# Will this change to a Trainium2 kernel pass its check?

The kernel runs 3 model parts in a row (siglip, confl, internlm) on the 8 cores of one Trainium2 chip. It is written with Tile and Bass and kept as a source tree under src/, which a build step joins into one file. The check builds it, runs it in the instruction-level simulator with the race detector on, and compares the outputs with a reference. The source before the change passes.

## The change

~~~diff
--- a/src/common/plan.py
+++ b/src/common/plan.py
@@ -39,8 +39,9 @@
                 ("csq", F, 128, 2, 4), ("ctot", F, 128, 2, 4), ("cstall", F, 128, 8, 8), ("cn", BF, 128, 4, 128))
     yield chain(68288, 70336, ("inverse", BF, 128, 3, 128))
     yield chain(67776, 86272, ("it1", F, 128, 256), ("it2", F, 128, 128), ("rot", F, 128, 128), ("prod", F, 128, 256), ("vT", BF, 128, 128),
-                ("vN", BF, 128, 128), ("qI", BF, 128, 128, 2), ("sT", F, 128, 256), ("im", F, 128, 4), ("isum", F, 128, 8),
-                ("iP", F, 128, 2, 128), ("iPb", BF, 128, 2, 128), ("idiag", BF, 128, 2, 128), ("iPT", BF, 128, 128, 2), ("mixI", BF, 128, 2, 128), ("y2o", BF, 128, 256))
+                ("vN", BF, 128, 128), ("qI", BF, 128, 128, 2), ("sT", F, 128, 256), ("im", F, 128, 6), ("isum", F, 128, 10),
+                ("iP", F, 128, 2, 128), ("iPb", BF, 128, 2, 128), ("idiag", BF, 128, 2, 128), ("iPT", BF, 128, 128, 2), ("mixI", BF, 128, 2, 128), ("y2o", BF, 128, 256),
+                ("rms1", F, 128, 1), ("rms", F, 128, 1), ("rscale", F, 128, 1))
 def weights():
     yield chain(86272, 94464, ("normS", BF, 128, 2, 288), ("normL", BF, 128, 10, 256))
     yield chain(94880, 128480, ("sw_qkv", BF, 128, 3, 9, 144), ("sw_o", BF, 128, 2, 1152), ("sw_up", BF, 128, 9, 538), ("sw_down", BF, 128, 5, 1152))
--- a/src/common/sems.py
+++ b/src/common/sems.py
@@ -3,10 +3,10 @@
 vec_in1 vec_in2 vec_in3 qk_pe qk_dve qk_act v_pe
 v_act v_dve res_pe h1_act h1_dve vec_in cst_dve vec_pe vec_dve rot_pe rot_dve
 rot_act tab_pe tab_dve norm_in row_in glu_pe glu_act glu_dve cv_pe cv_dve cv_tr
-cv_act sent sent0 norm_in2 y2_pe y2_act kt_pe kt_act il_pe il_dve il_act il_sq fold_dve il_fold
+cv_act sent sent0 il_rms norm_in2 y2_pe y2_act kt_pe kt_act il_pe il_dve il_act il_sq fold_dve il_fold
 fold_pe fold_w fold_k hand_pe y_dve""".split()
 HALVES = ["own_pe", "own_dve", "own_act", "res_in"]
-REMOTE = ["gat0", "gat1", "sct00", "sct01", "sct10", "sct11", "conv", "yout0", "yout1", "yout2", "last", "free", "hello"]
+REMOTE = ["gat0", "gat1", "sct00", "sct01", "sct10", "sct11", "conv", "yout0", "yout1", "yout2", "last", "free", "hello", "rms"]
 class Sems:
     def __init__(self, tc):
         for n in LOCAL:
--- a/src/internlm/mix.py
+++ b/src/internlm/mix.py
@@ -1,4 +1,4 @@
-from src.common import exchange, outputs
+from src.common import exchange, mlp, outputs
 from src.common.exchange import ARRIVE
 from src.common.warm import warm
 from src.internlm import plan
@@ -6,10 +6,12 @@
 BANKS = (7, 4)
 OUT = 0
 def residual(nc, a, s):
-    nc.tensor.wait_ge(s.il_dve, 1)
-    nc.tensor.matmul(a.f32(6, 256), a["perm"][:, :], a["y1_1"][:, :], start=True, stop=True).then_inc(s.y2_pe, 1)
+    mlp.free(nc, s, 2)
+    nc.tensor.wait_ge(s.y_dve, 3)
+    nc.tensor.matmul(a.f32(2, 256), a["perm"][:, :], a["y1_1"][:, :], start=True, stop=True).then_inc(s.y2_pe, 1)
     nc.scalar.wait_ge(s.y2_pe, 1)
-    nc.scalar.copy(a["y2"][:, :], a.f32(6, 256)).then_inc(s.y2_act, 1)
+    nc.scalar.copy(a["y2"][:, :], a.f32(2, 256)).then_inc(s.y2_act, 1)
+    s.pieces[2] = (s.y2_act, 1)
 def columns(a):
     return a["recv1"][:, 0:1, 0:256]
 def scatter(nc, a, s):
--- a/src/internlm/scores.py
+++ b/src/internlm/scores.py
@@ -1,4 +1,6 @@
 from concourse import mybir
+from src.common import mlp
+from src.common.exchange import ARRIVE
 from src.internlm.config import B, SCALE
 ALU = mybir.AluOpType
 ACT = mybir.ActivationFunctionType
@@ -7,6 +9,8 @@
 def cached(nc, a, s, hook):
     t, ps = nc.tensor, a.f32(2, 256)
     out = ps.rearrange("p (g b) -> p b g", g=2)
+    for bank in (2, 3):
+        mlp.free(nc, s, bank)
     t.wait_ge(s.il_dve, 2)
     for b in range(B):
         if b == LATE:
@@ -31,17 +35,22 @@
     return a.bank[1][:, 256:258]
 def softmax(nc, a, s, gap):
     v, sc = a.f32(3, 256).rearrange("p (g s) -> p g s", g=2), nc.scalar
-    d, m, sn, t = nc.vector, a["im"], fresh(a), a["isum"]
+    d, m, t, r, scale = nc.vector, a["im"], a["isum"], a["rms"][:, 0:1], a["rscale"][:, 0:1]
+    sn = m[:, 4:6]
+    d.wait_ge(s.rms, ARRIVE)
+    d.tensor_scalar(scale, r, SCALE, None, ALU.mult)
+    d.wait_ge(s.il_pe, 5)
+    d.tensor_scalar(sn, fresh(a), r, None, ALU.mult)
     d.wait_ge(s.il_pe, 8)
     d.tensor_reduce(m[:, 0:2], v, AX.X, ALU.max)
     d.drain()
     d.tensor_tensor(m[:, 0:2], m[:, 0:2], sn, ALU.max)
     d.drain()
-    d.tensor_scalar(m[:, 2:4], m[:, 0:2], -SCALE, None, ALU.mult).then_inc(s.il_dve, 1)
+    d.tensor_scalar(m[:, 2:4], m[:, 0:2], scale, -1.0, ALU.mult, ALU.mult).then_inc(s.il_dve, 1)
     sc.wait_ge(s.il_dve, 4)
     for g in range(2):
-        sc.activation(a["iP"][:, g, :], v[:, g, :], ACT.Exp, bias=m[:, 2 + g : 3 + g], scale=SCALE, accum_out=t[:, g : g + 1])
-        x = sc.activation(t[:, 2 + g : 3 + g], sn[:, g : g + 1], ACT.Exp, bias=m[:, 2 + g : 3 + g], scale=SCALE)
+        sc.activation(a["iP"][:, g, :], v[:, g, :], ACT.Exp, bias=m[:, 2 + g : 3 + g], scale=scale, accum_out=t[:, g : g + 1])
+        x = sc.activation(t[:, 2 + g : 3 + g], sn[:, g : g + 1], ACT.Exp, bias=m[:, 2 + g : 3 + g], scale=scale)
     x.then_inc(s.il_act, 1)
     gap()
     d.wait_ge(s.il_act, 4)
@@ -52,8 +61,10 @@
     for g in range(2):
         x = d.tensor_scalar(a["iPb"][:, g, :], a["iP"][:, g, :], t[:, 6 + g : 7 + g], None, ALU.mult)
     x.then_inc(s.il_dve, 1)
+    d.tensor_scalar(t[:, 8:10], t[:, 2:4], r, None, ALU.mult)
+    d.drain()
     for g in range(2):
-        d.tensor_scalar(a["idiag"][:, g, :], a["ident"][:, :], t[:, 2 + g : 3 + g], t[:, 6 + g : 7 + g], ALU.mult, ALU.mult)
+        d.tensor_scalar(a["idiag"][:, g, :], a["ident"][:, :], t[:, 8 + g : 9 + g], t[:, 6 + g : 7 + g], ALU.mult, ALU.mult)
     nc.tensor.wait_ge(s.il_dve, 5)
     pt = a.b16(4, 256)
     for g in range(2):
--- a/src/internlm/spread.py
+++ b/src/internlm/spread.py
@@ -4,24 +4,24 @@
 from src.internlm.config import EPS
 ALU = mybir.AluOpType
 BANK = 6
-def square(nc, a, s):
+def turn(nc, a, s):
     v, y, tmp = nc.vector, a["y1_1"][:, :], a["tmp1"][:, 0:256]
     v.drain()
+    v.transpose(a["hsend1"][:, 0:256].rearrange("p (c t) -> p c t", c=8), y.rearrange("p (q c) -> p c q", c=8)).then_inc(s.il_dve, 1)
     v.tensor_tensor_reduce(tmp, y, y, 1.0, 0.0, ALU.mult, ALU.add, a["mv"][:, 1, 0:1]).then_inc(s.il_sq, 1)
-def average(nc, a, s, own_done):
+def launch(nc, a, s):
+    nc.gpsimd.wait_ge(s.il_dve, 1)
+    exchange.gather(nc, s, a["hall1"][:, :, 0:256], a["hsend1"][:, 0:256], s.gat[1])
+    nc.gpsimd.wait_ge(s.il_rms, 1)
+    nc.gpsimd.remote_dma_broadcast_einops(a["rms"][:, :], a["rms1"][16:32, :], remote_sem=s.rms, local_sem=s.sent, repeat="R i f -> S (R i) f")
+def average(nc, a, s):
     nc.tensor.wait_ge(s.il_sq, 1)
-    nc.tensor.wait_ge(s.own_dve[1], own_done)
     nc.tensor.matmul(a.f32(BANK, 1), a["gsum"][:, :], a["mv"][:, 1, 0:1], start=True, stop=True).then_inc(s.il_pe, 1)
-def normalize(nc, a, s):
-    v, tot, xn = nc.vector, a["tot"][:, 1, :], a["xn1"][:, 0:256]
+def factor(nc, a, s):
+    v, tot = nc.vector, a["tot"][:, 1, :]
     v.wait_ge(s.il_pe, 1)
     v.tensor_scalar(tot[:, 1:2], a.f32(BANK, 1), -1.0 / 256, -EPS, ALU.mult, ALU.add)
     r = rsqrt1(v, tot[:, 1:2], a["nw"][:, 1, :])
     v.drain()
-    v.tensor_scalar(xn, a["y1_1"][:, :], r, None, ALU.mult)
-    v.drain()
-    v.transpose(a["hsend1"][:, 0:256].rearrange("p (c t) -> p c t", c=8), xn.rearrange("p (q c) -> p c q", c=8)).then_inc(s.il_dve, 1)
-def launch(nc, a, s):
-    nc.gpsimd.wait_ge(s.il_dve, 1)
-    exchange.gather(nc, s, a["hall1"][:, :, 0:256], a["hsend1"][:, 0:256], s.gat[1])
+    v.tensor_copy(a["rms1"][:, :], r).then_inc(s.il_rms, 1)
 
--- a/src/prologue.py
+++ b/src/prologue.py
@@ -4,7 +4,7 @@
 from src.internlm import plan as iplan
 from src.siglip import entry, qkv
 from src.siglip import plan as splan
-def first(nc, a, s, stream, ins, vs, vc, vt):
+def first(nc, a, s, stream, ins, vs, vc, vt, rows):
     pid = nc.scalar.partition_id()
     entry.load(nc, a, s, ins, pid)
     splan.vectors(vs, ins)
@@ -12,6 +12,7 @@
     splan.load(nc, a, stream, ins)
     consts.make(nc, a, s)
     exchange.prepare(nc, s)
+    cplan.norm_rows(nc, s, ins, rows)
     cplan.vectors(vc, vt, ins)
     iplan.vectors(vc, vt, ins)
     cplan.vectors_pid(vc, ins, pid)
@@ -28,11 +29,10 @@
     nc.scalar.wait_ge(s.vec_pe, 1)
     nc.scalar.copy(a["biasA"][:, :], ps[:, 0:9])
     nc.scalar.copy(a["gainA"][:, :], ps[:, 9:18]).then_inc(s.col_act, 1)
-def small(nc, a, s, stream, ins, rows):
+def small(nc, a, s, stream, ins):
     for eng in (nc.scalar, nc.gpsimd):
         eng.wait_ge(s.gat[1], ARRIVE)
     splan.load_norm(nc, a, s, ins)
-    cplan.norm_rows(nc, s, ins, rows)
     splan.load_rows(nc, a, stream, ins)
     cplan.load_rows(nc, a, stream, ins)
 def bulk(nc, a, s, stream, ins, rows, pid):
--- a/src/schedule.py
+++ b/src/schedule.py
@@ -119,12 +119,13 @@
     def last_norm():
         own.average(nc, a, s, 1, 5)
         chain.final(nc, a, s, 1, 5)
-        spread.square(nc, a, s)
-    def last_spread():
-        spread.average(nc, a, s, 13)
-        spread.normalize(nc, a, s)
+        spread.turn(nc, a, s)
+    def last_factor():
+        spread.average(nc, a, s)
+        spread.factor(nc, a, s)
     rest = []
-    down2(1, 0, {0: last_norm, 2: last_spread}, rest)
+    last_norm()
+    down2(1, 0, {2: last_factor}, rest)
     spread.launch(nc, a, s)
     key(7)
     mix.residual(nc, a, s)
@@ -140,11 +141,8 @@
     iqkv.rotate(nc, a, s)
     scores.cached(nc, a, s, lambda: (own.seed(nc, a, s, 0, 5, 256), own.total(nc, a, s, 0, 5, 256)))
     scores.softmax(nc, a, s, lambda: own.add(nc, a, s, 0, 5, 256, 0.5))
-    own.rows(nc, a, s, 0, own.place(a, 0, 5, 256))
     outputs.arrived(nc.scalar, s.yout1, 1)
     nc.scalar.nop().then_inc(s.fin1, 1)
-    own.average(nc, a, s, 0, 5)
-    chain.final(nc, a, s, 0, 5)
 def run(tc, ins, outs):
     nc = tc.nc
     ins = {n: t[(slice(None),) * len(t.shape)] for n, t in ins.items()}
@@ -158,22 +156,25 @@
     norms = nc.dram_tensor("norms", [10, 1024], BF)
     done = {(s.fin, 1): [full[0][:, :]], (s.fin1, 1): [full[2][:, :]], (s.fin3, 1): [full[1][:, :]], (s.fin2, 1): a.listed(None, range(8)) + [norms[:, :]]}
     with tc.tile_critical(name="layers", done=done):
-        pid = prologue.first(nc, a, s, stream, ins, vs, vc, vt)
+        pid = prologue.first(nc, a, s, stream, ins, vs, vc, vt, norms[:, :])
         start.run(nc, a, s, stream, a["vecS"][:, vs.col["b_q"] :], lambda: prologue.first_columns(nc, a, s, vs), lambda: prologue.columns(nc, a, s, vs, vt, vc),
-                  lambda: prologue.small(nc, a, s, stream, ins, norms[:, :]))
+                  lambda: prologue.small(nc, a, s, stream, ins))
         prologue.bulk(nc, a, s, stream, ins, norms[:, :], pid)
         blocks(nc, a, s, stream, vs, vc, full)
         tail(nc, a, s, full)
+        mix.values(nc, a, s, stream)
+        mix.gather(nc, a, s)
+        own.rows(nc, a, s, 0, own.place(a, 0, 5, 256))
+        own.average(nc, a, s, 0, 5)
+        chain.final(nc, a, s, 0, 5)
         nc.gpsimd.wait_ge(s.y_dve, 4)
         outputs.send(nc, s, s.yout2, (full[1], a["y1_0"][:, :], 0))
-        mix.values(nc, a, s, stream)
         outputs.arrived(nc.scalar, s.yout2, 1)
         nc.scalar.nop().then_inc(s.fin3, 1)
-        mix.gather(nc, a, s)
         mix.project(nc, a, s, stream, 7)
         outputs.arrived(nc.sync, s.yout0, 2)
         nc.sync.nop().then_inc(s.fin, 1)
-        nc.gpsimd.wait_ge(s.sent, 16 * (1 + 24 + 15 + 1))
+        nc.gpsimd.wait_ge(s.sent, 16 * (1 + 24 + 15 + 2))
         nc.gpsimd.wait_ge(s.sent0, outputs.ENGINES.bit_count() * 5)
         nc.gpsimd.wait_ge(s.hello, 16)
         outputs.arrived(nc.gpsimd, s.last, 1)
~~~

## Review

The change moves the InternLM normalization factor out of the gathered rows and into scores.py, and reorders tail work in src/schedule.py. Which banks does key name at the head of src/schedule.py?

~~~text
$ cat -n src/schedule.py | sed -n '1,60p'
1	from concourse import mybir
2	from src import prologue
3	from src.common import mlp, outputs, own, plan, vectors
4	from src.common.arena import Arena
5	from src.common.exchange import ARRIVE
6	from src.common.sems import Sems
7	from src.common.stream import Stream
8	from src.common.warm import table, warm
9	from src.confl import attn, chain, conv, ff, tables
10	from src.confl import plan as cplan
11	from src.confl import qkv as cqkv
12	from src.internlm import keys, mix, scores, spread
13	from src.internlm import qkv as iqkv
14	from src.siglip import attn as sattn
15	from src.siglip import chain as schain
16	from src.siglip import ff as sff
17	from src.siglip import start
18	ACT = mybir.ActivationFunctionType
19	BF = mybir.dt.bfloat16
20	def blocks(nc, a, s, stream, vs, vc, full):
21	    S, C = (lambda n: a["vecS"][:, vs.col[n] :]), (lambda n: a["vecC"][:, vc.col[n] :])
22	    C1 = lambda n: C(n)[:, 0:1]
23	    key = lambda c: keys.chunk(nc, a, s, stream, c, (4, 7))
24	    got = lambda h, k, factor, seeded=False: chain.collect(nc, a, s, h, k, factor, seeded)
25	    take = lambda h: chain.handover(nc, a, s, h, 1, 288)
26	    go = lambda h, k, n: chain.settle(nc, a, s, h, k, n)
27	    out = lambda h, k: own.launch(nc, a, s, h, k, 256)
28	    keep = lambda h, k: own.save(nc, a, s, h, k, 256)
29	    sattn.run(nc, a, s, stream)
30	    table(nc, a, ACT.Gelu_apprx_tanh, 0)
31	    warm(nc, a, 5, 4)
32	    schain.settle(nc, a, s, 0)
33	    own.launch(nc, a, s, 0, 0, 288)
34	    schain.collect(nc, a, s, 1)
35	    warm(nc, a, 4, 4)
36	    schain.settle(nc, a, s, 1)
37	    own.launch(nc, a, s, 1, 0, 288)
38	    warm(nc, a, 7, 4)
39	    up_bias = a["vecS"][:, vs.col["b_up"] : vs.col["b_up"] + 4], S("b_up_t")
40	    sff.up(nc, a, s, stream, 0, up_bias, {})
41	    tables.loaded(nc, s, stream)
42	    tables.expand(nc, a, s, stream, a["taps"])
43	    cqkv.clear(nc, a, s)
44	    sff.down(nc, a, s, stream, 0, {})
45	    sff.up(nc, a, s, stream, 1, up_bias, {3: lambda: take(0), 4: lambda: go(0, 1, 0)})
46	    sff.down(nc, a, s, stream, 1, {1: lambda: out(0, 1)})
47	    table(nc, a, ACT.Silu, 1)
48	    tables.turn(nc, a, s)
49	    warm(nc, a, 3, 4)
50	    up1 = lambda h, hooks: ff.up(nc, a, s, stream, h, "f1", 10 + 4 * h, 3, C("b_f1up"), cplan.F1UP, hooks)
51	    down1 = lambda h, hooks: ff.down(nc, a, s, stream, h, "f1", 10 + 4 * h, (24 + 4 * h, 20 + 4 * h, 4), cplan.F1DOWN, hooks)
52	    up1(0, {2: lambda: take(1), 3: lambda: go(1, 1, 0)})
53	    down1(0, {0: lambda: out(1, 1)})
54	    nc.tensor.wait_ge(s.tab_dve, 3)
55	    key(0)
56	    nc.tensor.wait_ge(s.up_act, 14)
57	    up1(1, {2: lambda: got(0, 2, 0.5), 3: lambda: go(0, 2, 1)})
58	    down1(1, {})
59	    nc.gpsimd.wait_ge(s.sct[1][1], ARRIVE * 3)
60	    out(0, 2)
~~~

Those lines showed key(7) using banks (4, 7). Where does the common plan place it1 to y2o, rms1, rms and rscale, and what else lies at bytes 67776 to 86272?

~~~text
$ cat -n src/common/plan.py | sed -n '1,75p'
1	from concourse import mybir
2	BF, F = mybir.dt.bfloat16, mybir.dt.float32
3	SLAB = 208896
4	def chain(o, end, *items):
5	    out = {}
6	    for name, dtype, *shape in items:
7	        n = 4 if dtype == F else 2
8	        for s in shape[1:]:
9	            n *= s
10	        out[name] = (o, shape, dtype)
11	        o += -(-n // 32) * 32
12	    assert o <= end, (items[0][0], o, end)
13	    return out
14	def constants():
15	    yield chain(0, 2176, ("ident", BF, 128, 128), ("sel", BF, 128, 2, 32), ("gsum", F, 128, 128), ("selg", BF, 4, 128),
16	                ("perm", BF, 128, 128), ("fold", F, 128, 32), ("ident32", F, 128, 128), ("junk", F, 128, 8), ("ones", F, 128, 1))
17	    yield chain(208352, 208896, ("ones1", F, 1, 128), ("eps", F, 1, 2, 2))
18	    yield chain(2176, 11072, ("biasA", BF, 128, 9), ("gainA", F, 128, 9), ("vecS", F, 128, 64),
19	                ("vecC", F, 128, 64), ("taps", F, 128, 17), ("brow", BF, 4, 8, 288), ("qkvb", F, 128, 6))
20	def owner():
21	    both = lambda name, dtype, n: ((name + "0", dtype, 128, n), (name + "1", dtype, 128, n))
22	    yield chain(11072, 22528, ("xown", F, 128, 2, 288), *both("xn", BF, 288), *both("tmp", F, 288),
23	                *both("hsend", BF, 288), ("st", F, 128, 2, 6), ("mv", F, 128, 2, 2), ("tot", F, 128, 2, 4), ("nw", F, 128, 2, 8),
24	                *both("y0_", BF, 288), *both("y1_", BF, 256), ("y2", BF, 128, 256),
25	                ("selh", BF, 128, 2, 32), ("selgh", BF, 4, 128))
26	def exchange():
27	    both = lambda name, *shape: ((name + "0", BF, *shape), (name + "1", BF, *shape))
28	    yield chain(22528, 55296, *both("hall", 128, 8, 288), *both("part", 128, 2, 1152), *both("recv", 128, 2, 1152), *both("hid", 128, 5, 256))
29	    yield chain(50176, 55296, ("y2all", BF, 128, 8, 256))
30	    yield chain(31744, 40960, ("h1", BF, 128, 9, 512))
31	    yield chain(50176, 55296, ("x64", BF, 64, 1152))
32	def scratch():
33	    yield chain(55296, 67776, ("qT", BF, 128, 2, 512), ("kT", BF, 128, 2, 512), ("V", BF, 128, 4, 144), ("P", BF, 128, 3, 512),
34	                ("PT", BF, 128, 2, 512), ("mixT", BF, 128, 2, 512), ("sm", F, 128, 4, 4))
35	    yield chain(55296, 67776, ("rowS", BF, 1, 5632))
36	    yield chain(67776, 86272, ("cs", BF, 128, 2, 4, 32), ("cexp", BF, 128, 8, 128), ("cosT", BF, 128, 512), ("sinT", BF, 128, 512),
37	                ("swap", BF, 128, 128), ("diag", BF, 128, 15, 128), ("uT", BF, 128, 526), ("qraw", BF, 128, 512), ("kraw", BF, 128, 512),
38	                ("vraw", BF, 128, 2, 256), ("rt", F, 128, 2, 256), ("sig", F, 128, 2, 256), ("cst", F, 128, 4, 6), ("cmv", F, 128, 4, 2),
39	                ("csq", F, 128, 2, 4), ("ctot", F, 128, 2, 4), ("cstall", F, 128, 8, 8), ("cn", BF, 128, 4, 128))
40	    yield chain(68288, 70336, ("inverse", BF, 128, 3, 128))
41	    yield chain(67776, 86272, ("it1", F, 128, 256), ("it2", F, 128, 128), ("rot", F, 128, 128), ("prod", F, 128, 256), ("vT", BF, 128, 128),
42	                ("vN", BF, 128, 128), ("qI", BF, 128, 128, 2), ("sT", F, 128, 256), ("im", F, 128, 4), ("isum", F, 128, 8),
43	                ("iP", F, 128, 2, 128), ("iPb", BF, 128, 2, 128), ("idiag", BF, 128, 2, 128), ("iPT", BF, 128, 128, 2), ("mixI", BF, 128, 2, 128), ("y2o", BF, 128, 256))
44	def weights():
45	    yield chain(86272, 94464, ("normS", BF, 128, 2, 288), ("normL", BF, 128, 10, 256))
46	    yield chain(94880, 128480, ("sw_qkv", BF, 128, 3, 9, 144), ("sw_o", BF, 128, 2, 1152), ("sw_up", BF, 128, 9, 538), ("sw_down", BF, 128, 5, 1152))
47	    yield chain(94464, 102656, ("v0", BF, 128, 32, 128))
48	    yield chain(102656, 110848, ("v1", BF, 128, 32, 128))
49	    yield chain(112096, 128480, ("v2", BF, 128, 32, 128), ("v3", BF, 128, 32, 128))
50	    yield chain(128480, 175584, ("cw_f1up", BF, 128, 8, 512), ("cw_f1down", BF, 128, 4, 1024), ("cw_qkv", BF, 128, 3, 8, 128), ("cw_o", BF, 128, 1, 1024),
51	                ("cw_pw1", BF, 128, 2, 8, 128), ("cw_pw2", BF, 128, 1, 1024), ("cw_f2up", BF, 128, 8, 512), ("cw_f2down", BF, 128, 4, 1024))
52	    yield chain(128480, 144864, ("iw_q", BF, 128, 16, 256), ("iw_k", BF, 128, 16, 128), ("iw_v", BF, 128, 16, 128))
53	    yield chain(144864, 153056, ("iw_o", BF, 128, 16, 256))
54	    yield chain(175584, SLAB, ("kTc", BF, 128, 128, 128))
55	    yield chain(191968, 208352, ("rowT", BF, 1, 2048), ("sg_qkv", BF, 128, 3, 9, 144))
56	    yield chain(175584, 191968, ("rowC", BF, 1, 4096))
57	def tables():
58	    for part in (constants, owner, exchange, scratch, weights):
59	        yield from part()
~~~

From those sizes, im starts at 72896 and isum at 72928; the growth of isum by 32 bytes puts rms1 at 76576, rms at 76608 and rscale at 76640, all inside uT (76480 to 77536). How does exchange.py gather and broadcast to other cores?

~~~text
$ grep -rnE '.*' src/common/exchange.py
1:ARRIVE = 16
2:def gather(nc, s, out, src, sem):
3:    return nc.gpsimd.remote_dma_broadcast_einops(out, src, remote_sem=sem, local_sem=s.sent, repeat="R p f -> S p R f")
4:def scatter(nc, s, out, src, sem):
5:    return nc.gpsimd.remote_dma_broadcast_einops(out, src, remote_sem=sem, local_sem=s.sent, rearrange="R (S i) u f -> S (R i) u f")
6:def prepare(nc, s):
7:    nc.gpsimd.remote_sem_update_broadcast(s.hello, s.sent, release=[])
~~~

exchange.py showed gather broadcasting one whole source into slot R, with arrival 16; the new send would place sixteen partitions of each sender at rows R times 16 plus i. How does project in internlm/qkv.py use hall1?

~~~text
$ grep -rnE '.*' src/internlm/qkv.py
1:from concourse import mybir
2:from src.common import tokens
3:from src.common.exchange import ARRIVE
4:from src.internlm import plan
5:from src.internlm.config import B, K
6:ALU = mybir.AluOpType
7:OUT = ((0, 0), (0, B), (1, 0), (7, 0))
8:HALF = (slice(0, 64), slice(64, 128))
9:def fold(nc, a, s, stream, gains, t):
10:    v = nc.vector
11:    for i in range(3):
12:        v.wait_ge(*stream.at(plan.W[2 * i + t]))
13:    t and v.drain()
14:    for part in (a["iw_q"], a["iw_k"], a["iw_v"]):
15:        for c in range(K):
16:            w, g = part[:, c, :], gains[:, c : c + 1]
17:            if t:
18:                x = v.scalar_tensor_tensor(w, part[:, K + c, :], g, w, ALU.mult, ALU.add)
19:            else:
20:                x = v.tensor_scalar(w, w, g, None, ALU.mult)
21:    x.then_inc(s.il_fold, 1)
22:def project(nc, a, s, arrived):
23:    t = nc.tensor
24:    t.wait_ge(s.il_fold, 2)
25:    t.wait_ge(s.kt_act, 16)
26:    t.wait_ge(s.gat[1], ARRIVE * arrived)
27:    for m, (bank, lo) in enumerate(OUT):
28:        part, first = ((a["iw_q"], 0), (a["iw_q"], B), (a["iw_k"], 0), (a["iw_v"], 0))[m]
29:        for c in range(K):
30:            w = part[:, c, first : first + B]
31:            x = t.matmul(a.bank[bank][:, lo : lo + B], w, tokens.tile(a["hall1"], c, 1), start=c == 0, stop=c == K - 1)
32:        m and x.then_inc(s.il_pe, 1)
33:    nc.scalar.wait_ge(s.il_pe, 4)
34:    nc.scalar.copy(a["vT"][:, :], a.f32(7, B)).then_inc(s.il_act, 1)
35:def angles(nc, a):
36:    nc.vector.tensor_scalar(a["taps"][HALF[1], 16:17], a["taps"][HALF[1], 16:17], -1.0, None, ALU.mult)
37:def turn(nc, a, ps, tmp, out):
38:    v, cos, sin = nc.vector, a["taps"][:, 15:16], a["taps"][:, 16:17]
39:    for z in range(2):
40:        v.tensor_scalar(tmp[HALF[z], :], ps[HALF[1 - z], :], sin[HALF[1 - z], :], None, ALU.mult)
(53 lines in all)
~~~

What does scores.py do before the change in cached, softmax and any later function, line by line?

~~~text
$ cat -n src/internlm/scores.py | sed -n '1,80p'
1	from concourse import mybir
2	from src.internlm.config import B, SCALE
3	ALU = mybir.AluOpType
4	ACT = mybir.ActivationFunctionType
5	AX = mybir.AxisListType
6	LATE = 96
7	def cached(nc, a, s, hook):
8	    t, ps = nc.tensor, a.f32(2, 256)
9	    out = ps.rearrange("p (g b) -> p b g", g=2)
10	    t.wait_ge(s.il_dve, 2)
11	    for b in range(B):
12	        if b == LATE:
13	            t.wait_ge(s.il_dve, 3)
14	            for g in range(2):
15	                x = t.matmul(fresh(a)[:, g : g + 1], a["prod"][:, g * B : g * B + B], a["ones"][:, 0:1], start=True, stop=True, skip_group_check=True)
16	            x.then_inc(s.il_pe, 1)
17	        x = t.matmul(out[:, b, :], a["kTc"][:, b, :], a["qI"][:, b, :], start=b == 0, stop=b == B - 1, skip_group_check=True)
18	    x.then_inc(s.il_pe, 1)
19	    nc.scalar.wait_ge(s.il_pe, 6)
20	    nc.scalar.copy(a["sT"][:, :], ps).then_inc(s.il_act, 1)
21	    t.wait_ge(s.il_act, 1)
22	    t.transpose(a.b16(6, B), a["vT"][:, :], a["ident"][:, :]).then_inc(s.il_pe, 1)
23	    nc.scalar.wait_ge(s.il_pe, 7)
24	    nc.scalar.copy(a["vN"][:, :], a.b16(6, B)).then_inc(s.il_act, 1)
25	    t.wait_ge(s.il_act, 2)
26	    for g in range(2):
27	        x = t.transpose(a.f32(3, 256)[:, g * 128 : g * 128 + 128], a["sT"][:, g * 128 : g * 128 + 128], a["ident32"][:, :])
28	    x.then_inc(s.il_pe, 1)
29	    hook()
30	def fresh(a):
31	    return a.bank[1][:, 256:258]
32	def softmax(nc, a, s, gap):
33	    v, sc = a.f32(3, 256).rearrange("p (g s) -> p g s", g=2), nc.scalar
34	    d, m, sn, t = nc.vector, a["im"], fresh(a), a["isum"]
35	    d.wait_ge(s.il_pe, 8)
36	    d.tensor_reduce(m[:, 0:2], v, AX.X, ALU.max)
37	    d.drain()
38	    d.tensor_tensor(m[:, 0:2], m[:, 0:2], sn, ALU.max)
39	    d.drain()
40	    d.tensor_scalar(m[:, 2:4], m[:, 0:2], -SCALE, None, ALU.mult).then_inc(s.il_dve, 1)
41	    sc.wait_ge(s.il_dve, 4)
42	    for g in range(2):
43	        sc.activation(a["iP"][:, g, :], v[:, g, :], ACT.Exp, bias=m[:, 2 + g : 3 + g], scale=SCALE, accum_out=t[:, g : g + 1])
44	        x = sc.activation(t[:, 2 + g : 3 + g], sn[:, g : g + 1], ACT.Exp, bias=m[:, 2 + g : 3 + g], scale=SCALE)
45	    x.then_inc(s.il_act, 1)
46	    gap()
47	    d.wait_ge(s.il_act, 4)
48	    d.tensor_tensor(t[:, 4:6], t[:, 0:2], t[:, 2:4], ALU.add)
49	    d.drain()
50	    d.reciprocal(t[:, 6:8], t[:, 4:6])
51	    d.drain()
52	    for g in range(2):
53	        x = d.tensor_scalar(a["iPb"][:, g, :], a["iP"][:, g, :], t[:, 6 + g : 7 + g], None, ALU.mult)
54	    x.then_inc(s.il_dve, 1)
55	    for g in range(2):
56	        d.tensor_scalar(a["idiag"][:, g, :], a["ident"][:, :], t[:, 2 + g : 3 + g], t[:, 6 + g : 7 + g], ALU.mult, ALU.mult)
57	    nc.tensor.wait_ge(s.il_dve, 5)
58	    pt = a.b16(4, 256)
59	    for g in range(2):
60	        x = nc.tensor.transpose(pt[:, g * 128 : g * 128 + 128], a["iPb"][:, g, :], a["ident"][:, :])
61	    x.then_inc(s.il_pe, 1)
62	    d.wait_ge(s.il_pe, 9)
63	    d.tensor_copy(a["iPT"][:, :, :], pt.rearrange("p (g b) -> p b g", g=2)).then_inc(s.il_dve, 1)
~~~

scores.py showed il_pe increments at lines 16, 18, 22, 28 and 61 and il_dve at 40, 54 and 63; qkv.py showed project writing banks 0, 1 and 7. What does the rest of internlm/qkv.py (turn and rotate) wait for and increment?

~~~text
$ cat -n src/internlm/qkv.py | sed -n '37,53p'
37	def turn(nc, a, ps, tmp, out):
38	    v, cos, sin = nc.vector, a["taps"][:, 15:16], a["taps"][:, 16:17]
39	    for z in range(2):
40	        v.tensor_scalar(tmp[HALF[z], :], ps[HALF[1 - z], :], sin[HALF[1 - z], :], None, ALU.mult)
41	    v.drain()
42	    return v.scalar_tensor_tensor(out, ps, cos, tmp, ALU.mult, ALU.add)
43	def rotate(nc, a, s):
44	    v = nc.vector
45	    q = a["qI"][:, :, :].rearrange("p b g -> p g b")
46	    by_group = lambda t: t.rearrange("p (g b) -> p g b", g=2)
47	    v.wait_ge(s.il_pe, 2)
48	    turn(nc, a, by_group(a.f32(0, 2 * B)), by_group(a["it1"][:, :]), q).then_inc(s.il_dve, 1)
49	    v.wait_ge(s.il_pe, 3)
50	    turn(nc, a, a.f32(1, B), a["it2"][:, 0:B], a["rot"][:, :])
51	    v.drain()
52	    k = a["rot"][:, :].unsqueeze(1).broadcast_to([128, 2, B])
53	    v.tensor_tensor(by_group(a["prod"][:, :]), q, k, ALU.mult).then_inc(s.il_dve, 1)
~~~

What do free and s.pieces in src/common/mlp.py do, and how do hooks and the later list run in its up and down?

~~~text
$ cat -n src/common/mlp.py | sed -n '1,75p'
1	from concourse import mybir
2	from src.common import exchange, tokens
3	from src.common.exchange import ARRIVE
4	ACT = mybir.ActivationFunctionType
5	def up(nc, a, s, h, n, K, w, sizes, func, bias, arrived, loaded, hooks):
6	    t, hall, hid = nc.tensor, a[f"hall{h}"], a[f"hid{h}"]
7	    t.wait_ge(s.gat[h], ARRIVE * arrived)
8	    t.wait_ge(*loaded)
9	    for m, rows in enumerate(sizes):
10	        ps = a.f32((n + m) % 2, 256)
11	        free(nc, s, (n + m) % 2)
12	        if n + m > 1:
13	            t.wait_ge(s.up_act, n + m - 1)
14	        for c in range(K):
15	            i = t.matmul(ps[0:rows, :], w(c, m), tokens.half(hall, c), start=c == 0, stop=c == K - 1)
16	        i.then_inc(s.up_pe, 1)
17	        nc.scalar.wait_ge(s.up_pe, n + m + 1)
18	        nc.scalar.activation(hid[0:rows, m, :], ps[0:rows, :], func, bias=bias(m)[0:rows, 0:1]).then_inc(s.up_act, 1)
19	        hooks.get(m, lambda: None)()
20	def pieces(D):
21	    return [(u, lo, min(512, D - lo)) for u in range(2) for lo in range(0, D, 512)]
22	def free(nc, s, bank):
23	    if bank in s.pieces:
24	        nc.tensor.wait_ge(*s.pieces.pop(bank))
25	def steps(nc, a, s, h, n, D, lhs, sizes, w, ready, loaded, dve=(), later=None, banks=(2, 3)):
26	    t, part, count = nc.tensor, a[f"part{h}"], len(pieces(D)) // 2
27	    def copied(q):
28	        mine = sum(p in dve for p in range(q))
29	        return n[1] + q - mine, n[2] + mine
30	    def step(q, u, lo, cols):
31	        if q == 0:
32	            t.wait_ge(*loaded)
33	        bank = banks[(n[0] + q) % len(banks)]
34	        free(nc, s, bank)
35	        ps, on_dve = a.f32(bank, cols), q in dve
36	        s.pieces[bank] = (s.dn_dve, copied(q + 1)[1]) if on_dve else (s.dn_act, copied(q + 1)[0])
37	        for m, rows in enumerate(sizes):
38	            if q == 0 or (u == 1 and lo == 0):
39	                t.wait_ge(*ready[m] if q == 0 else ready[-1])
40	            i = t.matmul(ps, lhs(m, u), w[0:rows, m, lo : lo + cols], start=m == 0, stop=m == len(sizes) - 1)
41	        i.then_inc(s.dn_pe, 1)
42	        eng = nc.vector if on_dve else nc.scalar
43	        eng.wait_ge(s.dn_pe, n[0] + q + 1)
44	        out = part[:, u, lo : lo + cols]
45	        (eng.tensor_copy(out, ps) if on_dve else eng.copy(out, ps)).then_inc(s.dn_dve if on_dve else s.dn_act, 1)
46	        if q % count == count - 1:
47	            send = lambda: scatter(nc, a, s, h, u, D, copied(q + 1))
48	            send() if later is None else later.append(send)
49	    return [lambda q=q, p=p: step(q, *p) for q, p in enumerate(pieces(D))]
50	def down(todo, hooks):
51	    for q, step in enumerate(todo):
52	        step()
53	        hooks.get(q, lambda: None)()
54	def scatter(nc, a, s, h, u, D, copies):
55	    nc.gpsimd.wait_ge(s.dn_act, copies[0])
56	    nc.gpsimd.wait_ge(s.dn_dve, copies[1])
57	    exchange.scatter(nc, s, a[f"recv{h}"][:, u : u + 1, 0:D], a[f"part{h}"][:, u : u + 1, 0:D], s.sct[h][u])
~~~

What do seed, total, add, rows, average, place and launch in src/common/own.py wait for, and which banks and semaphores do they use?

~~~text
$ cat -n src/common/own.py | sed -n '1,80p'
1	from concourse import mybir
2	from src.common import exchange
3	from src.common.exchange import ARRIVE
4	from src.common.rsqrt import rsqrt1
5	ALU = mybir.AluOpType
6	BANK = 5
7	BIAS = (0, 1, 4, 5, 6, 7)
8	DIRECT = ((3, 4), (2, 3, 4, 5))
9	HALVED = (2, 5)
10	def place(a, h, k, W):
11	    return a.f32(BANK + h, W) if k in DIRECT[h] else a["xown"][:, h, 0:W]
12	def ones(a, h, k):
13	    return (a["selh"], a["selgh"]) if k in DIRECT[h] and k in HALVED else (a["sel"], a["selg"])
14	def stat(a, h):
15	    return a.bank[BANK + h][:, 500:502]
16	def epsilon(nc, a, h, k, first):
17	    return nc.tensor.matmul(stat(a, h), a["ones1"][:, :], a["eps"][:, int(k > 0), :], start=first, stop=False, skip_group_check=True)
18	def seed(nc, a, s, h, k, W):
19	    t, ps, direct = nc.tensor, a.f32(BANK + h, W), k in DIRECT[h]
20	    t.wait_ge(s.own_dve[h], 2 * k + 2)
21	    t.wait_ge(s.own_act[h], sum(j < k for j in DIRECT[h]))
22	    if direct:
23	        t.matmul(ps, a["ident32"][:, :], a["xown"][:, h, 0:W], start=True, stop=False, skip_group_check=True)
24	    epsilon(nc, a, h, k, not direct)
25	    t.matmul(ps, ones(a, h, k)[1][:, :], a["brow"][:, BIAS[k], 0:W], start=False, stop=False, skip_group_check=True)
26	def total(nc, a, s, h, k, W):
27	    t, ps, recv, sel = nc.tensor, a.f32(BANK + h, W), a[f"recv{h}"], ones(a, h, k)[0]
28	    for u in range(2):
29	        t.wait_ge(s.sct[h][u], ARRIVE * (k + 1))
30	        for g in range(4):
31	            i = t.matmul(ps[32 * g : 32 * g + 32, :], sel[:, u, :], recv[:, u, g * W : g * W + W], start=False, stop=u == 1, skip_group_check=True)
32	    i.then_inc(s.own_pe[h], 1)
33	def add(nc, a, s, h, k, W, factor):
34	    v, x = nc.vector, a["xown"][:, h, 0:W]
35	    v.drain()
36	    v.wait_ge(s.own_pe[h], 2 * k + 2)
37	    if k not in DIRECT[h]:
38	        v.scalar_tensor_tensor(x, a.f32(BANK + h, W), factor, x, ALU.mult, ALU.add)
39	        v.drain()
40	def update(nc, a, s, h, k, W, factor=1.0):
41	    add(nc, a, s, h, k, W, factor)
42	    rows(nc, a, s, h, place(a, h, k, W))
43	def rows(nc, a, s, h, x):
44	    v, st, mv = nc.vector, a["st"][:, h, :], a["mv"][:, h, :]
45	    v.bn_stats(st, x)
46	    v.drain()
47	    v.bn_aggr(mv, st)
48	    v.drain()
49	    v.scalar_tensor_tensor(mv[:, 1:2], mv[:, 0:1], mv[:, 0:1], mv[:, 1:2], ALU.mult, ALU.add).then_inc(s.own_dve[h], 1)
50	def average(nc, a, s, h, k):
51	    nc.tensor.wait_ge(s.own_dve[h], 2 * k + 3)
52	    nc.tensor.matmul(stat(a, h), a["gsum"][:, :], a["mv"][:, h, :], start=False, stop=True, skip_group_check=True).then_inc(s.own_pe[h], 1)
53	def moments(nc, a, s, h, k):
54	    v, ps, tot = nc.vector, stat(a, h), a["tot"][:, h, :]
55	    v.wait_ge(s.own_pe[h], 2 * k + 3)
56	    v.tensor_scalar(tot[:, 2:3], ps[:, 0:1], ps[:, 0:1], ps[:, 1:2], ALU.mult, ALU.subtract)
57	    return ps[:, 0:1], rsqrt1(v, tot[:, 2:3], a["nw"][:, h, :])
58	def normalize(nc, a, s, h, k, W, gain, bias):
59	    v, xn, tmp = nc.vector, a[f"xn{h}"][:, 0:W], a[f"tmp{h}"][:, 0:W]
60	    mean, r = moments(nc, a, s, h, k)
61	    v.scalar_tensor_tensor(tmp, place(a, h, k, W), mean, gain, ALU.subtract, ALU.mult)
62	    v.drain()
63	    v.scalar_tensor_tensor(xn, tmp, r, bias, ALU.mult, ALU.add)
64	    turn(nc, a, s, h, W)
65	def turn(nc, a, s, h, W):
66	    v, xn, K = nc.vector, a[f"xn{h}"][:, 0:W], W // 32
67	    v.drain()
68	    v.transpose(a[f"hsend{h}"][:, 0:W].rearrange("p (c t) -> p c t", c=K), xn.rearrange("p (q c) -> p c q", c=K)).then_inc(s.own_dve[h], 1)
69	def save(nc, a, s, h, k, W):
70	    nc.scalar.wait_ge(s.own_dve[h], 2 * k + 4)
71	    nc.scalar.copy(a["xown"][:, h, 0:W], place(a, h, k, W)).then_inc(s.own_act[h], 1)
72	def launch(nc, a, s, h, k, W, hold=True):
73	    nc.gpsimd.wait_ge(s.own_dve[h], 2 * k + 4)
74	    exchange.gather(nc, s, a[f"hall{h}"][:, :, 0:W], a[f"hsend{h}"][:, 0:W], s.gat[h])
75	    if hold:
76	        nc.gpsimd.wait_ge(s.gat[h], ARRIVE * (k + 2))
~~~

What do collect, settle and final in src/confl/chain.py do, who increments y_dve, and which tensors do they touch for piece 5?

~~~text
$ cat -n src/confl/chain.py | sed -n '1,80p'
1	from src.common import own
2	from src.confl.config import W
3	MOVES = ((0, 0, 256, 0, 0), (1, 0, 32, 0, 256), (1, 32, 224, 1, 0), (2, 0, 64, 1, 224), (2, 64, 192, 2, 0), (3, 0, 96, 2, 192), (3, 96, 160, 3, 0))
4	def collect(nc, a, s, h, k, factor, seeded=False):
5	    seeded or own.seed(nc, a, s, h, k, W)
6	    own.total(nc, a, s, h, k, W)
7	    own.update(nc, a, s, h, k, W, factor)
8	def handover(nc, a, s, h, k, Ws):
9	    v, t, x, y, ps = nc.vector, nc.tensor, a["xown"][:, h, :], a[f"y0_{h}"], a.f32(own.BANK + h, Ws)
10	    own.seed(nc, a, s, h, k, Ws)
11	    own.total(nc, a, s, h, k, Ws)
12	    v.drain()
13	    v.wait_ge(s.own_pe[h], 2 * k + 2)
14	    v.tensor_tensor(y[:, :], ps, x[:, 0:Ws], own.ALU.add).then_inc(s.y_dve, 1)
15	    t.wait_ge(s.y_dve, h + 1)
16	    for g, lo, n, src, first in MOVES:
17	        t.matmul(ps[32 * g : 32 * g + 32, lo : lo + n], a["ident"][:, 32 * src : 32 * src + 32], y[:, first : first + n], start=True, stop=True, skip_group_check=True)
18	    own.epsilon(nc, a, h, k, False).then_inc(s.hand_pe, 1)
19	    v.wait_ge(s.hand_pe, h + 1)
20	    v.tensor_copy(x[:, 0:W], ps[:, 0:W])
21	    v.drain()
22	    own.rows(nc, a, s, h, x[:, 0:W])
23	def norm(a, n):
24	    return a["normL"][:, 2 * n, :], a["normL"][:, 2 * n + 1, :]
25	def settle(nc, a, s, h, k, n):
26	    own.average(nc, a, s, h, k)
27	    own.normalize(nc, a, s, h, k, W, *norm(a, n))
28	def final(nc, a, s, h, k):
29	    v, x, tmp, (gain, bias) = nc.vector, own.place(a, h, k, W), a[f"tmp{h}"][:, 0:W], norm(a, 4)
30	    mean, r = own.moments(nc, a, s, h, k)
31	    v.scalar_tensor_tensor(tmp, x, mean, gain, own.ALU.subtract, own.ALU.mult)
32	    v.drain()
33	    v.scalar_tensor_tensor(a[f"y1_{h}"][:, :], tmp, r, bias, own.ALU.mult, own.ALU.add).then_inc(s.y_dve, 1)
~~~

What do residual, scatter, values, gather and project in src/internlm/mix.py do before the change, and which banks, semaphores and queues do they use?

~~~text
$ cat -n src/internlm/mix.py | sed -n '1,75p'
1	from src.common import exchange, outputs
2	from src.common.exchange import ARRIVE
3	from src.common.warm import warm
4	from src.internlm import plan
5	from src.internlm.config import B
6	BANKS = (7, 4)
7	OUT = 0
8	def residual(nc, a, s):
9	    nc.tensor.wait_ge(s.il_dve, 1)
10	    nc.tensor.matmul(a.f32(6, 256), a["perm"][:, :], a["y1_1"][:, :], start=True, stop=True).then_inc(s.y2_pe, 1)
11	    nc.scalar.wait_ge(s.y2_pe, 1)
12	    nc.scalar.copy(a["y2"][:, :], a.f32(6, 256)).then_inc(s.y2_act, 1)
13	def columns(a):
14	    return a["recv1"][:, 0:1, 0:256]
15	def scatter(nc, a, s):
16	    nc.gpsimd.wait_ge(s.y2_act, 1)
17	    exchange.scatter(nc, s, columns(a), a["y2"][:, :].unsqueeze(1), s.free)
18	def values(nc, a, s, stream):
19	    t, n = nc.tensor, B // 2
20	    t.wait_ge(s.il_dve, 6)
21	    t.wait_ge(s.il_act, 3)
22	    for half, bank in enumerate(BANKS):
23	        ps, mine = a.f32(bank, 2 * n), slice(half * n, half * n + n)
24	        out = ps.rearrange("p (g b) -> p b g", g=2)
25	        t.matmul(ps.rearrange("p (g b) -> p g b", g=2), a["vN"][:, :], a["idiag"][:, :, mine], start=True, stop=False, skip_group_check=True)
26	        for b in range(B)[mine]:
27	            part, c = divmod(b, plan.VB)
28	            if b % plan.KB == 0 and b // plan.KB in plan.VAL:
29	                t.wait_ge(*stream.at(plan.VAL[b // plan.KB]))
30	            x = t.matmul(out[:, b - half * n, :], a[f"v{part}"][:, c, :], a["iPT"][:, b, :], start=False, stop=b % n == n - 1, skip_group_check=True)
31	        x.then_inc(s.il_pe, 1)
32	        nc.vector.wait_ge(s.il_pe, 10 + half)
33	        nc.vector.tensor_copy(a["mixI"][:, :, mine], ps.rearrange("p (g b) -> p g b", g=2)).then_inc(s.il_dve, 1)
34	def gather(nc, a, s):
35	    nc.gpsimd.wait_ge(s.il_dve, 8)
36	    exchange.gather(nc, s, a["hall0"][:, :, 0:256], a["mixI"][:, :, :].rearrange("p g b -> p (g b)"), s.gat[0])
37	def project(nc, a, s, stream, arrived):
38	    t, ps = nc.tensor, a.f32(OUT, 256)
39	    t.wait_ge(*stream.at(plan.WO))
40	    t.wait_ge(s.free, ARRIVE)
41	    t.matmul(ps, a["ident"][:, :], columns(a)[:, 0, :], start=True, stop=False, skip_group_check=True)
42	    warm(nc, a, 10, 1)
43	    t.wait_ge(s.gat[0], ARRIVE * arrived)
44	    for k in range(16):
45	        r, g = divmod(k, 2)
46	        x = t.matmul(ps, a["hall0"][:, r, g * 128 : g * 128 + 128], a["iw_o"][:, k, :], start=False, stop=k == 15, skip_group_check=True)
47	    x.then_inc(s.il_pe, 1)
48	    nc.vector.wait_ge(s.il_pe, 12)
49	    nc.vector.tensor_copy(a["y2o"][:, :], ps).then_inc(s.il_dve, 1)
50	    nc.gpsimd.wait_ge(s.il_dve, 9)
51	    outputs.send_columns(nc, s, a["y2all"], a["y2o"][:, :], s.last)
~~~

The hazards are rms1, rms and rscale inside uT; bank 2 reuse by residual; gather order in the tail; partition order of rms; and semaphore counts. chain.py showed y_dve 3 comes from final(1, 5). Who reads and writes uT, in which rms1, rms and rscale now lie?

~~~text
$ grep -rnE '"uT"|"diag"|"y2o"|"tmp1"|s\.conv|il_sq|"mv"|s\.pieces|mlp\.free|uT\[' src
src/prologue.py:68:    wait(s.conv, 1)
src/schedule.py:86:        mlp.free(nc, s, b)
src/internlm/mix.py:49:    nc.vector.tensor_copy(a["y2o"][:, :], ps).then_inc(s.il_dve, 1)
src/internlm/mix.py:51:    outputs.send_columns(nc, s, a["y2all"], a["y2o"][:, :], s.last)
src/internlm/spread.py:8:    v, y, tmp = nc.vector, a["y1_1"][:, :], a["tmp1"][:, 0:256]
src/internlm/spread.py:10:    v.tensor_tensor_reduce(tmp, y, y, 1.0, 0.0, ALU.mult, ALU.add, a["mv"][:, 1, 0:1]).then_inc(s.il_sq, 1)
src/internlm/spread.py:12:    nc.tensor.wait_ge(s.il_sq, 1)
src/internlm/spread.py:14:    nc.tensor.matmul(a.f32(BANK, 1), a["gsum"][:, :], a["mv"][:, 1, 0:1], start=True, stop=True).then_inc(s.il_pe, 1)
src/internlm/keys.py:10:        mlp.free(nc, s, banks[i])
src/common/mlp.py:23:    if bank in s.pieces:
src/common/mlp.py:24:        nc.tensor.wait_ge(*s.pieces.pop(bank))
src/common/mlp.py:36:        s.pieces[bank] = (s.dn_dve, copied(q + 1)[1]) if on_dve else (s.dn_act, copied(q + 1)[0])
src/common/plan.py:23:                *both("hsend", BF, 288), ("st", F, 128, 2, 6), ("mv", F, 128, 2, 2), ("tot", F, 128, 2, 4), ("nw", F, 128, 2, 8),
src/common/plan.py:37:                ("swap", BF, 128, 128), ("diag", BF, 128, 15, 128), ("uT", BF, 128, 526), ("qraw", BF, 128, 512), ("kraw", BF, 128, 512),
src/common/plan.py:43:                ("iP", F, 128, 2, 128), ("iPb", BF, 128, 2, 128), ("idiag", BF, 128, 2, 128), ("iPT", BF, 128, 128, 2), ("mixI", BF, 128, 2, 128), ("y2o", BF, 128, 256))
src/common/own.py:44:    v, st, mv = nc.vector, a["st"][:, h, :], a["mv"][:, h, :]
src/common/own.py:52:    nc.tensor.matmul(stat(a, h), a["gsum"][:, :], a["mv"][:, h, :], start=False, stop=True, skip_group_check=True).then_inc(s.own_pe[h], 1)
src/common/sems.py:6:cv_act sent sent0 norm_in2 y2_pe y2_act kt_pe kt_act il_pe il_dve il_act il_sq fold_dve il_fold
src/confl/tables.py:20:        v.tensor_scalar(a["diag"][:, j, :], ident[:, :], taps[:, j : j + 1], None, ALU.mult)
src/confl/tables.py:21:    v.memset(a["uT"][:, :], 0.0).then_inc(s.tab_dve, 1)
src/confl/conv.py:24:    nc.vector.scalar_tensor_tensor(a["uT"][:, 7 + 256 * h : 263 + 256 * h], a.f32(GLU[h][0], 256), vec("b_u"), a["sig"][:, h, :], ALU.add, ALU.mult).then_inc(s.glu_dve, 1)
src/confl/conv.py:30:            x = p.matmul(a.f32(CV[t], 128), a["uT"][:, t * 128 + j : t * 128 + j + 128], a["diag"][:, j, :], start=j == 0, stop=j == TAPS - 1)
src/confl/conv.py:42:    exchange.gather(nc, s, a["cstall"][:, :, :], mv[:, :, :].rearrange("p t z -> p (t z)"), s.conv)
src/confl/conv.py:45:    v.wait_ge(s.conv, ARRIVE)
src/confl/qkv.py:29:        mlp.free(nc, s, SWAP[i])
src/confl/qkv.py:39:    mlp.free(nc, s, VT[h])
~~~

uT is last read at conv.py line 30. Who decides the token order of the gathered rows: how do tile and half in src/common/tokens.py lay out hall1, and is it R times 16 plus i for the second half?

~~~text
$ grep -rnE '.*' src/common/tokens.py
1:def half(hall, c):
2:    return hall[:, :, c * 32 : c * 32 + 32].rearrange("p r (u i) -> p u r i", u=2)
3:def tile(hall, c, u):
4:    return hall[:, :, c * 32 + u * 16 : c * 32 + u * 16 + 16]
~~~

tokens.py lines 3 and 4 give token r times 16 plus i for half 1, matching rows 16 to 31 of rms1. The increment of the small broadcast and rsqrt1 are open.

## Verdict

1. The change gathers unnormalized y1_1, broadcasts the RMS factor separately and moves tail work.
2. Values: tokens.tile gives half 1 at r*16+i, the rows to which rms1[16:32] is sent. Cached scores take r once through scale, the fresh score takes r again in sn, idiag takes r for v.
3. Memory: rms1 (76576), rms (76608) and rscale (76640) lie in uT (76480 to 77536). PE reads uT at conv.py 30; later PE counts order DVE (own.py 36). A remote factor follows the sender's total(1, 5), which waits for sct from each core, sent after its PE work.
4. Bank 2: residual frees it, waits for y_dve 3 (handovers give 1 and 2, final(1, 5) gives 3) and records y2_act; cached frees 2 and 3. key(7) uses 4 and 7. Bank 6 is rewritten in cached after il_dve 2, behind factor in DVE order.
5. Counts: il_dve and il_pe keep their numbers; sent grows by one send.
6. Tail: the hall0 gather follows il_dve 8, behind own.add and sct[0] from each core. PE values, DVE rows, PE average and DVE final form no cycle; banks 7, 4 and 5 are distinct.
7. Open: the increment of 16 for the small broadcast. The sixteen-partition scatter is a precedent, so it likely holds.
8. Result: likely passes.

Forecast: passes.

## The check

~~~text
tile_stack_siglip_confl_internlm.py: 41 modules, 1586 lines
Relative error of output 0 in the simulator: 3.650e-03
Relative error of output 1 in the simulator: 4.978e-03
Relative error of output 2 in the simulator: 6.309e-03
1 passed
~~~

## What the pass rests on

The check passed, so the open point on the small broadcast did not fail. The wait on rms in softmax of scores.py is the one order between the eight remote writes of a["rms"] and the DVE reads. What does the check report when that wait stands behind the first two reads?

In softmax the wait of DVE for s.rms to reach ARRIVE, 16, guards a["rms"] before scale and sn are computed from it. The gather that PE waited for through gat[1] is issued before the factor is sent, so its arrival does not order the factor's write. With the wait moved behind these two reads, the count is still consumed before the kernel ends, but nothing orders the reads of scale and sn with the remote writes. The race detector should then report a data race on the bytes of rms.

~~~diff
--- a/src/internlm/scores.py
+++ b/src/internlm/scores.py
@@ -37,10 +37,10 @@
     v, sc = a.f32(3, 256).rearrange("p (g s) -> p g s", g=2), nc.scalar
     d, m, t, r, scale = nc.vector, a["im"], a["isum"], a["rms"][:, 0:1], a["rscale"][:, 0:1]
     sn = m[:, 4:6]
-    d.wait_ge(s.rms, ARRIVE)
     d.tensor_scalar(scale, r, SCALE, None, ALU.mult)
     d.wait_ge(s.il_pe, 5)
     d.tensor_scalar(sn, fresh(a), r, None, ALU.mult)
+    d.wait_ge(s.rms, ARRIVE)
     d.wait_ge(s.il_pe, 8)
     d.tensor_reduce(m[:, 0:2], v, AX.X, ALU.max)
     d.drain()
~~~

The build should succeed and the simulator likely stops with RaceCondition between a DVE read of rms and a remote write of it; a failed read of stale uT bytes is the less likely outcome.

~~~text
tile_stack_siglip_confl_internlm.py: 41 modules, 1586 lines
E   concourse.bass_interp.WorkerRaceCondition: Worker process crashed during simulation: 1 (exit code 1), 3 (exit code 1), 4 (exit code 1), 6 (exit code 1), 8 (exit code 1)
E   Worker 1 raised bass_rust.RaceCondition: Multi-core race on timed_kernel/rms_185: prior op issued by core 0, current op issued by core 0 (detected on core 0)
E   READ(timed_kernel/rms_185) without proper synchronization with prior op WRITE(timed_kernel/rms_185) that updates rms to 2, but this READ only waited on rms >= 0.
E   Prior Instruction I-3506 :  PL RemoteDMABroadcastHostgenTriggerAnt wait:S[il_rms]>=1 out=[dt.float32@timed_kernel/rms_185_set:[[1, 128], [1, 1]]] in=[dt.float32@timed_kernel/rms1_184_set+16:[[1, 16], [1, 1]]] contiguous_bytes=4 remote_sem=194 remote_sem_name=rms local_sem_update=SyncUpdate(sync_type='semaphore', id=154, ant_name='sent', update_mode='sem-add-imm', update_value=16, update_reg=None) src_stride_d=0 src_stride_i=262144 src_stride_j=0 dst_stride_s=4194304 dst_stride_i=262144 dst_stride_j=0 dim_i=16 dim_j=1 dst_shared=False cce=0 cce_dtype=0 replica_group_size=8 port_peer_only=False  layer=timed_kernel
E   Current Instruction I-4028 : DVE TensorScalarPtr out=[dt.float32@timed_kernel/rscale_186_set:[[1, 128], [1, 1]]] in=[dt.float32@timed_kernel/rms_185_set:[[1, 128], [1, 1]], 0.088388348] op0=AluOpType.mult reverse0=False op1=AluOpType.bypass reverse1=False apply_transpose=False is_tensor_scalar_addr=False is_scalar_tensor_tensor=False is_tensor_tensor_scan=False negate_second_output=False  layer=timed_kernel
E   Prior WRITE AP: PhysicalAccessPattern(ap=[[1, 16], [1, 1]], offset=0, dtype=dt.float32, dynamic_ap_info=None, memref='timed_kernel/rms_185', memsetref='timed_kernel/rms_185_set', shape_register=None, bass_ap=None)
E   Current READ AP: PhysicalAccessPattern(ap=[[1, 128], [1, 1]], offset=0, dtype=dt.float32, dynamic_ap_info=None, memref='timed_kernel/rms_185', memsetref='timed_kernel/rms_185_set', shape_register=None, bass_ap=None)
E   Shadow view of prior WRITE:1704
E   Shadow view of current READ:1968
E   Prior Instruction Traceback:
E     File "test_sim_stack_siglip_confl_internlm.py", line 1161, in test_tile_stack_siglip_confl_internlm
E       _rtest()
E     File "test_sim_stack_siglip_confl_internlm.py", line 867, in test_tile_stack_siglip_confl_internlm
E       _ret = tile_stack_siglip_confl_internlm_kernel(tc, ins, outs)
E     File "src/main.py:6, in tile_stack_siglip_confl_internlm_kernel
E       schedule__run(tc, ins, outs)
E     File "src/schedule.py:163, in schedule__run
E       schedule__blocks(nc, a, s, stream, vs, vc, full)
E     File "src/schedule.py:129, in schedule__blocks
E       internlm_spread__launch(nc, a, s)
E     File "src/internlm/spread.py:16, in internlm_spread__launch
E       nc.gpsimd.remote_dma_broadcast_einops(a["rms"][:, :], a["rms1"][16:32, :], remote_sem=s.rms, local_sem=s.sent, repeat="R i f -> S (R i) f")
E     File "concourse/bass.py", line 830, in remote_dma_broadcast_einops
E   Current Instruction Traceback:
E     File "test_sim_stack_siglip_confl_internlm.py", line 1161, in test_tile_stack_siglip_confl_internlm
E       _rtest()
E     File "test_sim_stack_siglip_confl_internlm.py", line 867, in test_tile_stack_siglip_confl_internlm
E       _ret = tile_stack_siglip_confl_internlm_kernel(tc, ins, outs)
E     File "src/main.py:6, in tile_stack_siglip_confl_internlm_kernel
E       schedule__run(tc, ins, outs)
E     File "src/schedule.py:164, in schedule__run
E       schedule__tail(nc, a, s, full)
E     File "src/schedule.py:143, in schedule__tail
E       internlm_scores__softmax(nc, a, s, lambda: common_own__add(nc, a, s, 0, 5, 256, 0.5))
E     File "src/internlm/scores.py:40, in internlm_scores__softmax
E       d.tensor_scalar(scale, r, internlm_config__SCALE, None, internlm_scores__ALU.mult)
E   caused by RuntimeError: in instruction I-4028: OpDebugInfo(OpDebugInfoData { op_name: None, tensorizer_id: None, filename: Some("tile_stack_siglip_confl_internlm.py"), lineno: Some(1174), bass_funcname: Some("internlm_scores__softmax"), kernel_name: Some("test_tile_stack_siglip_confl_internlm:timed_kernel"), 
E   (The other workers' errors are in this exception's `raised`, and on stderr.)
1 failed
~~~

## Why

The changed kernel passed. In src/internlm/spread.py, launch broadcasts rms1[16:32] into the tile rms with s.rms as its remote semaphore, and in src/internlm/scores.py softmax waits on DVE for ARRIVE on s.rms before scale and sn are computed from rms. With that wait moved behind these two reads, the run ended in RaceCondition: the DVE read of rms at scores.py line 40 had waited only on rms >= 0, while core 0's own broadcast updates rms to 2. The runs do not isolate the other parts, such as the bytes shared with uT, bank 2 in residual, or the new order after tail. In these runs, the broadcast tile rms was read without a reported race where the wait on s.rms stood before the first read, and raced where it stood behind two reads.

Read before the verdict: src/schedule.py:1-60, src/common/plan.py:1-75, src/internlm/scores.py:1-80, src/internlm/qkv.py:37-53, src/common/mlp.py:1-75, src/common/own.py:1-80, src/confl/chain.py:1-80, src/internlm/mix.py:1-75.
